# Will this change to a Trainium2 kernel pass its check?

The kernel runs 3 model parts in a row (nomic, lumina, bloom560) on the 8 cores of one Trainium2 chip. It is written with Tile and Bass and kept as a source tree under src/, which a build step joins into one file. The check builds it, runs it in the instruction-level simulator with the race detector on, and compares the outputs with a reference. The source before the change passes.

## The change

~~~diff
--- a/src/bloom/first.py
+++ b/src/bloom/first.py
@@ -5,7 +5,7 @@
 from src.lumina.mod import mod
 def gate_up(k):
     nc, pe, act, dve = k.nc, k.pe, k.act, k.dve
-    x = k.at("l_h2")[:, 0, :].rearrange("p (b j) -> p b j", b=LKB)
+    x = k.at("l_h2_0")[:, 0, :].rearrange("p (b j) -> p b j", b=LKB)
     ps = [k.bank(i)[:, 0:64].rearrange("p (f t) -> p f t", f=FB) for i in range(2)]
     pe.wait(k.free[0], k.free[1])
     for out, w in zip(ps, (k.t["l_gate"], k.t["l_up"])):
--- a/src/common/exchange.py
+++ b/src/common/exchange.py
@@ -1,10 +1,15 @@
 from contextlib import ExitStack
-ALL = [list(range(8))]
-GATHER, ROWS, SCATTER = ("R p c -> S p R c", "repeat"), ("R p c -> S (R p) c", "repeat"), ("R p s f -> s p R f", "rearrange")
+from concourse.libnrt import PhysicalAddress, get_dma_mask_from_physical, logical_to_physical_core_id
+from concourse.mybir import EngineType
+CORES = 8
+ALL = [list(range(CORES))]
+GATHER, SCATTER = ("R p c -> S p R c", "repeat"), ("R p s f -> s p R f", "rearrange")
+FIRST = ("to core 0", None)
 GROUPS = (
-    {"mod": ("l_mod", GATHER), "n_mix": ("n_recv", SCATTER), "z": ("l_zs", GATHER), "y0": ("y0_rows", ROWS)},
-    {"l_mix": ("l_recv", SCATTER), "x16": ("b_x16s", GATHER), "h2": ("l_h2", GATHER), "b_part0": ("b_px", GATHER), "b_mix": ("b_every", GATHER)},
-    {"b_parts": ("b_parts", GATHER), **{f"rs{c}": (f"l_sum{c}", SCATTER) for c in range(3)}, **{f"y1_{c}": (f"y1_rows{c}", ROWS) for c in range(3)}},
+    {"mod": ("l_mod", GATHER), "n_mix": ("n_recv", SCATTER), "z": ("l_zs", GATHER), "y0": ("y0_rows", FIRST)},
+    {"l_mix": ("l_recv", SCATTER), "x16": ("b_x16s", GATHER), **{f"h2_{q}": (f"l_h2_{q}", GATHER) for q in range(4)},
+     "b_part0": ("b_px", GATHER), "b_mix": ("b_every", GATHER)},
+    {"b_parts": ("b_parts", GATHER), **{f"rs{c}": (f"l_sum{c}", SCATTER) for c in range(3)}, **{f"y1_{c}": (f"y1_rows{c}", FIRST) for c in range(3)}},
 )
 class Exchange:
     def __init__(self, k, dram):
@@ -17,9 +22,31 @@
         self.cc = self.stack.enter_context(self.k.tc.collective(replica_groups=ALL, shared_outs=list(self.outs.values()), sems=len(self.outs)))
     def send(self, name, src):
         pattern, form = self.transfers[name][1]
-        out, sem = self.outs[name], self.cc.sems[list(self.transfers).index(name)]
+        out, sem = self._out_and_sem(name)
         inc = self.cc.remote_dma_broadcast_einops(out, src, remote_sem=sem, **{form: pattern})
         self.cc.wait_inc(sem, inc, acquire=[out])
+    def send_to_first(self, name, src):
+        out, sem = self._out_and_sem(name)
+        n = src.shape[0]
+        for arm in self.k.tc.SwitchCoreId([EngineType.Pool]):
+            rank = arm.logical % CORES
+            if rank == 0:
+                self.cc.wait_inc(sem, sum(_mask(arm, r).bit_count() for r in range(1, CORES)), acquire=[out])
+            else:
+                to = _address(arm, 0)
+                self.cc.remote_dma(out[n * rank : n * rank + n, :], src, remote_sem=sem, pid=to.pnc, routing_id=to.rid, dma_engine_mask=_mask(arm, rank))
+    def _out_and_sem(self, name):
+        return self.outs[name], self.cc.sems[list(self.transfers).index(name)]
     def close(self):
         self.stack.close()
+def _physical(arm, rank):
+    return logical_to_physical_core_id(arm.logical - arm.logical % CORES + rank, int(arm) // 128)
+def _address(arm, rank):
+    return PhysicalAddress.from_phys(_physical(arm, rank))
+def _mask(arm, rank):
+    return get_dma_mask_from_physical(_physical(arm, rank), _physical(arm, 0))
+def on_first(k, engine):
+    for arm in k.tc.SwitchCoreId([engine]):
+        if arm.logical % CORES == 0:
+            yield
 
--- a/src/common/plan.py
+++ b/src/common/plan.py
@@ -20,8 +20,8 @@
     second = lumina.work(heads["qT"].at, end(heads))
     low = bloom.persist(end(second))
     third = bloom.work(end(low))
-    h = pack(ring[f"ring{KEPT.stop}"].at, ("l_recv", (128, 8, 192), BF), ("l_h2", (128, 8, 1536), BF))
-    parts = pack(h["l_h2"].at, *((f"l_sum{c}", (128, 8, 512), BF) for c in range(3)))
+    h = pack(ring[f"ring{KEPT.stop}"].at, ("l_recv", (128, 8, 192), BF), *((f"l_h2_{q}", (128, 8, 384), BF) for q in range(4)))
+    parts = pack(h["l_h2_0"].at, *((f"l_sum{c}", (128, 8, 512), BF) for c in range(3)))
     assert end(first) <= ring["ring0"].at and end(third) <= ring[f"ring{KEPT.start}"].at and end(parts) <= SLAB
     out = [const, kept, recv1, recv2, heads, first, second, low, third, ring, h, parts]
     assert sum(map(len, out)) == len(set().union(*out)), "two buffers of one name"
--- a/src/lumina/ffn.py
+++ b/src/lumina/ffn.py
@@ -6,24 +6,24 @@
     k.t["l_units"] = units
     k.t["l_gate"], k.t["l_up"] = (lambda b, f, n=n: units[n][b // 4][:, b % 4, f * 128 : f * 128 + 128] for n in ("gate", "up"))
     k.t["l_down"] = lambda b, o: units["down"][o // 4][:, b, o % 4 * 128 : o % 4 * 128 + 128]
-def tokens(k, b, a):
-    return k.at("l_h2")[:].rearrange("p r (b j) -> p r b j", b=KB)[:, 4 * a : 4 * a + 4, b, :]
 def hidden(k, steps, side):
     nc, pe, act, dve = k.nc, k.pe, k.act, k.dve
-    for f, a in steps:
-        i = a
+    for q, f in steps:
+        i = f % 2
         banks, done = (4 + i, 6 + i), []
+        x = k.at(f"l_h2_{q}")[:].rearrange("p r (b j) -> p b r j", b=KB)
         for bank, w in zip(banks, (k.t["l_gate"], k.t["l_up"])):
+            ps = k.bank(bank)[:, 0:256]
             pe.wait(k.free[bank])
             for b in range(KB):
-                inst = nc.tensor.matmul(k.bank(bank), w(b, f), tokens(k, b, a), start=b == 0, stop=b == KB - 1)
+                inst = nc.tensor.matmul(ps, w(b, f), x[:, b], start=b == 0, stop=b == KB - 1)
             done.append(pe.tick(inst))
             if bank == banks[0]:
-                t = act.do([done[0], k.t.get(f"l_tanh{i}")], nc.scalar.activation, k.at(f"l_tanh{i}")[:], k.bank(bank), TANH, scale=0.5)
-                s = k.free[bank] = k.t[f"l_tanh{i}"] = dve.do([t], nc.vector.scalar_tensor_tensor, k.at(f"l_silu{i}")[:], k.at(f"l_tanh{i}")[:], 1.0, k.bank(bank), ADD, MUL)
+                t = act.do([done[0], k.t.get(f"l_tanh{i}")], nc.scalar.activation, k.at(f"l_tanh{i}")[:], ps, TANH, scale=0.5)
+                s = k.free[bank] = k.t[f"l_tanh{i}"] = dve.do([t], nc.vector.scalar_tensor_tensor, k.at(f"l_silu{i}")[:], k.at(f"l_tanh{i}")[:], 1.0, ps, ADD, MUL)
             next(side, None)
-        cols = slice(512 * a, 512 * a + 512)
-        k.free[banks[1]] = k.t["l_hid"] = dve.do([s, done[1]], nc.vector.scalar_tensor_tensor, k.at("l_hid")[:, f, cols], k.at(f"l_silu{i}")[:], 0.5, k.bank(banks[1]), MUL, MUL)
+        cols = slice(256 * q, 256 * q + 256)
+        k.free[banks[1]] = k.t["l_hid"] = dve.do([s, done[1]], nc.vector.scalar_tensor_tensor, k.at("l_hid")[:, f, cols], k.at(f"l_silu{i}")[:], 0.5, ps, MUL, MUL)
 def down(k, c, side):
     nc, pe, act, dve = k.nc, k.pe, k.act, k.dve
     part = k.at(f"l_part{c % 2}")
@@ -36,8 +36,8 @@
                 inst = nc.tensor.matmul(k.bank(bank), k.t["l_down"](b, 4 * c + i), k.at("l_hid")[:, b, 512 * a : 512 * a + 512], start=b == 0, stop=b == FB - 1)
             done = pe.tick(inst)
             lane, copy = (act, nc.scalar.copy) if a else (dve, nc.vector.tensor_copy)
-            dst = part[:, 4 * a : 4 * a + 4, i, :]
-            k.free[bank] = lane.do([done], copy, dst, k.bank(bank).rearrange("p (r j) -> p r j", r=4))
+            dst = part[:, :, i, 64 * a : 64 * a + 64].rearrange("p r (q j) -> p q r j", q=2)
+            k.free[bank] = lane.do([done], copy, dst, k.bank(bank).rearrange("p (q r j) -> p q r j", q=2, r=8))
             next(side, None)
     k.stream.release(k.t["l_units"]["down"][c], done)
 def rows(k, c):
--- a/src/lumina/oproj.py
+++ b/src/lumina/oproj.py
@@ -4,6 +4,8 @@
 from src.common.norm import Norm
 from src.lumina.config import EPS, KB, OWN
 from src.lumina.mod import mod
+def quarters(ap):
+    return ap.rearrange("p (q j) -> p q j", q=4)
 def transpose_mix(k):
     nc, pe = k.nc, k.pe
     flat = k.at("l_recv")[:].rearrange("p r e -> p (r e)")
@@ -22,7 +24,8 @@
     nc, pe, act, dve = k.nc, k.pe, k.act, k.dve
     keys(k, range(8), 2)
     transpose_mix(k)
-    x, xT, xb, mT = k.at("l_res"), k.at("l_xT"), k.at("l_xb"), k.at("l_mT")
+    x, xT, mT = k.at("l_res"), k.at("l_xT"), k.at("l_mT")
+    xb = k.at("l_xb")[:].rearrange("p q b j -> p b q j")
     w, gate = Weights(k, "l_o", 3, 4, 512), mod(k, 2)
     norm = Norm(k, x, k.at("l_c"), k.at("l_sq"), k.at("l_ln")[:], k.at("l_r")[:], KB, OWN, 3, EPS, (6, 7))
     pe.wait(*k.t["l_mT"].values())
@@ -35,10 +38,10 @@
         if o % 4 == 3:
             w.release(done)
         if o:
-            norm.add(o - 1, xb[:, o - 1, :], cast)
+            norm.add(o - 1, xb[:, o - 1], cast)
         ready = k.free[b] = dve.do([done], nc.vector.scalar_tensor_tensor, x[:, o, :], k.bank(b)[:, 0:OWN], gate[:, o : o + 1], xT[:, o % 6, :], MUL, ADD)
-        cast = act.do([ready], nc.scalar.copy, xb[:, o, :], x[:, o, :])
-    norm.add(KB - 1, xb[:, KB - 1, :], cast)
+        cast = act.do([ready], nc.scalar.copy, xb[:, o], quarters(x[:, o, :]))
+    norm.add(KB - 1, xb[:, KB - 1], cast)
     norm.center(ready)
     k.act.do([], nc.scalar.copy, k.at("b_x16")[:], x[:, 0:8, 0:16])
     dve.wait(norm.rstd())
@@ -48,5 +51,5 @@
     for b in range(KB):
         scaled = dve.tick(nc.vector.scalar_tensor_tensor(c[:, b, :], c[:, b, :], scale[:, b : b + 1], norm.r, MUL, MUL))
         act.wait(scaled)
-        k.t["l_xb"][b] = act.tick(nc.scalar.activation(xb[:, b, :], c[:, b, :], IDENT, bias=shift[:, b : b + 1]))
+        k.t["l_xb"][b] = act.tick(nc.scalar.activation(xb[:, b], quarters(c[:, b, :]), IDENT, bias=shift[:, b : b + 1]))
 
--- a/src/lumina/plan.py
+++ b/src/lumina/plan.py
@@ -19,10 +19,10 @@
     )
     attn = pack(at, ("l_pT0", (128, KT, 512), BF), ("l_pT1", (128, KT, 512), BF), ("b_keys", (128, 16, 2, 4, 64), BF))
     tail = pack(
-        heads, ("l_res", (128, KB, OWN), F32), ("l_xb", (128, KB, OWN), BF), ("l_c", (128, KB, OWN), F32),
-        *((f"l_{n}{i}", (128, 512), F32) for i in range(2) for n in ("tanh", "silu")), ("l_hid", (128, 4, 1024), BF),
+        heads, ("l_res", (128, KB, OWN), F32), ("l_xb", (128, 4, KB, 32), BF), ("l_c", (128, KB, OWN), F32),
+        *((f"l_{n}{i}", (128, 256), F32) for i in range(2) for n in ("tanh", "silu")), ("l_hid", (128, 4, 1024), BF),
     )
-    over = pack(tail["l_tanh0"].at, ("l_mT", (128, KB, OWN), BF), ("l_sq", (128, KB, OWN), BF))
+    over = pack(tail["l_hid"].at, ("l_mT", (128, KB, OWN), BF), ("l_sq", (128, KB, OWN), BF))
     assert tail["l_hid"].end <= attn["b_keys"].at and tail["l_res"].end <= at
     down = pack(attn["b_keys"].at, *((f"l_part{i}", (128, 8, 4, 128), BF) for i in range(2)))
     last = pack(tail["l_c"].at, ("l_yT", (128, KB, OWN), BF), *((f"l_rows{c}", (128, 512), BF) for c in range(CHUNKS)))
--- a/src/nomic/inputs.py
+++ b/src/nomic/inputs.py
@@ -24,9 +24,9 @@
         k.t["n_own"] = sem.tick(nc.sync.dma_start(own[64:80, i, :], x[bass.ds(pid * 16 + 128 * i, 16), :]))
 def load_tables(k):
     nc, sem = k.nc, Load(k.tc, "n_tab")
-    h = nc.scalar.partition_id() // 4
+    h = nc.gpsimd.partition_id() // 4
     cos, sin = k.at("n_cos"), k.at("n_sin")
     for i, hh in enumerate((h, 1 - h)):
-        load_rows(nc.scalar, sem, cos[:, 5 * i : 5 * i + 5, :], k.ins["nomic_cos"], hh, [(0, 4), (4, 5)])
-        k.t["n_tab"] = load_rows(nc.scalar, sem, sin[:, 5 * i : 5 * i + 5, 1, :], k.ins["nomic_sin"], hh, [(0, 4), (4, 5)])
+        load_rows(nc.gpsimd, sem, cos[:, 5 * i : 5 * i + 5, :], k.ins["nomic_cos"], hh, [(0, 4), (4, 5)])
+        k.t["n_tab"] = load_rows(nc.gpsimd, sem, sin[:, 5 * i : 5 * i + 5, 1, :], k.ins["nomic_sin"], hh, [(0, 4), (4, 5)])
 
--- a/src/schedule.py
+++ b/src/schedule.py
@@ -1,10 +1,11 @@
+from concourse.mybir import EngineType
 from src.bloom import attend as b_attend
 from src.bloom import cache, final, first, setup
 from src.bloom import ffn as b_ffn
 from src.common import consts, heads
 from src.common.arena import SLAB
 from src.common.core import Core
-from src.common.exchange import Exchange
+from src.common.exchange import Exchange, on_first
 from src.common.names import BF
 from src.common.plan import loads, whole
 from src.common.section import section
@@ -17,11 +18,11 @@
 from src.nomic import attend, ffn, inputs, oproj, output, qkv
 def nomic(k, ex):
     with section(k, "nomic_qkv"):
+        k.stream.feed(2, k.act)
         inputs.load_x(k)
-        k.stream.feed(2, k.act)
-        inputs.load_tables(k)
         k.nc.scalar.preload_act_table_set(k.EXP_LN)
         consts.fill(k)
+        inputs.load_tables(k)
         consts.load(k)
         heads.fill(k)
         k.stream.feed()
@@ -48,12 +49,13 @@
         fold.bias(k, 6)
         l_inputs.tables(k)
         output.run(k)
-    ex.send("y0", k.at("n_y0")[:].rearrange("p h c -> p (h c)"))
+    ex.send_to_first("y0", k.at("n_y0")[:].rearrange("p h c -> p (h c)"))
 def lumina(k, ex):
     with section(k, "lumina_qkv"):
         l_qkv.run(k)
     y0 = ex.outs["y0"]
     ex.next_group()
+    store_own_y0(k)
     store_y0(k, y0)
     with section(k, "lumina_attention"):
         setup.load(k)
@@ -62,8 +64,10 @@
     ex.send("l_mix", k.at("l_mix")[:])
     with section(k, "lumina_oproj"):
         l_oproj.run(k)
-    ex.send("h2", k.at("l_xb")[:].rearrange("p b c -> p (b c)"))
-    ex.send("x16", k.at("b_x16")[:].rearrange("p b t -> p (b t)"))
+    for q in range(4):
+        ex.send(f"h2_{q}", k.at("l_xb")[:, q, :, :].rearrange("p b j -> p (b j)"))
+        if q == 0:
+            ex.send("x16", k.at("b_x16")[:].rearrange("p b t -> p (b t)"))
     with section(k, "bloom_keys"):
         setup.run(k, 1)
         cache.keys(k, range(8, 16), 2)
@@ -74,15 +78,17 @@
         l_ffn.hidden(k, [(0, 0)], iter(()))
         first.down(k)
     ex.send("b_part0", k.at("b_part0")[:].rearrange("p b t -> p (b t)"))
+    steps = [(q, f) for q in range(4) for f in range(4)][1:]
     with section(k, "lumina_hidden1"):
-        l_ffn.hidden(k, [(0, 1)], iter(()))
+        l_ffn.hidden(k, steps[:2], iter(()))
         side = b_attend.steps(k)
-        l_ffn.hidden(k, [(1, 0), (1, 1), (2, 0), (2, 1)], side)
-        assert next(side, True), "bloom's attention has steps left"
+        l_ffn.hidden(k, steps[2:9], side)
+        for _ in side:
+            pass
     ex.send("b_mix", k.at("b_mix")[:])
     with section(k, "lumina_hidden2"):
         side = b_ffn.steps(k)
-        l_ffn.hidden(k, [(3, 0), (3, 1)], side)
+        l_ffn.hidden(k, steps[9:], side)
         for _ in side:
             pass
     ex.next_group()
@@ -100,15 +106,24 @@
 def finish(k, ex, c):
     with section(k, f"lumina_rows{c}"):
         l_ffn.rows(k, c)
-    ex.send(f"y1_{c}", k.at(f"l_rows{c}")[:])
-    rows = ex.outs[f"y1_{c}"].rearrange("(r h j) c -> r h j c", r=8, h=2)
+    ex.send_to_first(f"y1_{c}", k.at(f"l_rows{c}")[:])
+    rows, out = ex.outs[f"y1_{c}"].rearrange("(r h j) c -> r h j c", r=8, h=2), k.outs[1][:, 512 * c : 512 * c + 512]
     for h in range(2):
-        k.nc.sync.dma_start(k.outs[1][512 * h : 512 * h + 512, 512 * c : 512 * c + 512].rearrange("(r j) c -> r j c", r=8), rows[:, h, :, :])
+        k.nc.scalar.dma_start(out[512 * h : 512 * h + 64, :], k.at(f"l_rows{c}")[64 * h : 64 * h + 64, :])
+    for _ in on_first(k, EngineType.SP):
+        for h in range(2):
+            k.nc.sync.dma_start(out[512 * h + 64 : 512 * h + 512, :].rearrange("(r j) c -> r j c", r=7), rows[1:, h, :, :])
+def store_own_y0(k):
+    out, y0 = k.outs[0], k.at("n_y0")
+    for h in range(2):
+        k.nc.scalar.dma_start(out[256 + 512 * h : 320 + 512 * h, :], y0[0:64, h, :])
+        k.nc.scalar.dma_start(out[128 * h : 128 * h + 16, :], y0[64:80, h, :])
 def store_y0(k, rows):
     rows, out = rows.rearrange("(r j) (h c) -> r j h c", r=8, h=2), k.outs[0]
-    for h in range(2):
-        k.nc.scalar.dma_start(out[256 + 512 * h : 768 + 512 * h, :].rearrange("(r j) c -> r j c", r=8), rows[:, 0:64, h, :])
-        k.nc.scalar.dma_start(out[128 * h : 128 * h + 128, :].rearrange("(r j) c -> r j c", r=8), rows[:, 64:80, h, :])
+    for _ in on_first(k, EngineType.SP):
+        for h in range(2):
+            k.nc.sync.dma_start(out[320 + 512 * h : 768 + 512 * h, :].rearrange("(r j) c -> r j c", r=7), rows[1:, 0:64, h, :])
+            k.nc.sync.dma_start(out[128 * h + 16 : 128 * h + 128, :].rearrange("(r j) c -> r j c", r=7), rows[1:, 64:80, h, :])
 def run(tc, ins, outs):
     nc = tc.nc
     base = (nc.sbuf_base + 31) // 32 * 32
~~~

## Review

No result has been printed yet; the diff alters the exchanges, the l_h2 buffers, the order of hidden steps and the output stores. In src/lumina/plan.py the diff edits the pack calls of tail and over. What are the offsets and neighbours of l_res, l_xb, l_c, l_tanh0, l_hid, l_mT and l_part there?

~~~text
$ cat -n src/lumina/plan.py | sed -n '1,60p'
1	from src.common.arena import end, pack
2	from src.common.names import BF, F32
3	from src.common.stream import matrix
4	from src.lumina.config import KB, KT, OWN
5	CHUNKS = 3
6	def persist(at):
7	    return pack(
8	        at, ("l_cond", (128, 2, 12), F32), ("l_c12", (128, 12), BF), ("l_own", (128, 9), F32), ("l_mod", (128, 8, 9), F32), ("l_scale", (128, 2, 12), F32),
9	        ("l_shift", (128, 12), BF), ("l_w", (128, 6, 576), BF), ("l_wt", (128, 576), F32), ("l_bias", (33, 576), BF), ("l_ones", (33, 128), BF),
10	        ("l_xT", (128, 6, OWN), BF), ("l_ln", (128, OWN), F32), ("l_r", (128, OWN), F32),
11	    )
12	def work(heads, at):
13	    front = pack(
14	        at, ("l_c6", (128, 6, OWN), F32), ("l_sq6", (128, 6, OWN), BF), ("l_z", (128, 6, OWN), BF),
15	        ("l_cos", (128, KT, 32), BF), ("l_sin", (128, KT, 32), BF), ("l_gain", (128, 2, 64), BF), ("l_tabs", (128, 2, 2, KT, 64), BF),
16	        *((f"l_{n}{i}", s, t) for i in range(2) for n, s, t in (
17	            ("raw", (128, 6, 64), BF), ("ra", (128, 6, 64), BF), ("rb", (128, 6, 64), BF), ("rot", (128, 6, 64), BF),
18	            ("sqh", (128, 6, 64), BF), ("ss", (128, 6), F32), ("lnh", (128, 6), F32), ("rs", (128, 6), F32))),
19	    )
20	    attn = pack(at, ("l_pT0", (128, KT, 512), BF), ("l_pT1", (128, KT, 512), BF), ("b_keys", (128, 16, 2, 4, 64), BF))
21	    tail = pack(
22	        heads, ("l_res", (128, KB, OWN), F32), ("l_xb", (128, KB, OWN), BF), ("l_c", (128, KB, OWN), F32),
23	        *((f"l_{n}{i}", (128, 512), F32) for i in range(2) for n in ("tanh", "silu")), ("l_hid", (128, 4, 1024), BF),
24	    )
25	    over = pack(tail["l_tanh0"].at, ("l_mT", (128, KB, OWN), BF), ("l_sq", (128, KB, OWN), BF))
26	    assert tail["l_hid"].end <= attn["b_keys"].at and tail["l_res"].end <= at
27	    down = pack(attn["b_keys"].at, *((f"l_part{i}", (128, 8, 4, 128), BF) for i in range(2)))
28	    last = pack(tail["l_c"].at, ("l_yT", (128, KB, OWN), BF), *((f"l_rows{c}", (128, 512), BF) for c in range(CHUNKS)))
29	    return {**front, **attn, **tail, **over, **down, **last}
30	def loads_mod(ins):
31	    w = ins["lumina_w_mod"]
32	    return [("l_wmod", (128, 4, 384), [(0, w[u * 512 : u * 512 + 512, c * 384 : c * 384 + 384])]) for c in range(3) for u in range(3)]
33	def loads(ins):
34	    qkv = []
35	    for u in range(4):
36	        rows = slice(u * 384, u * 384 + 384)
37	        qkv.append(("l_qkv", (128, 3, 576), [(192 * i, ins[f"lumina_w_{n}"][rows, :]) for i, n in enumerate("kvq")]))
38	    ffn = [unit for n in ("gate", "up", "down") for unit in matrix(f"l_{n}", ins[f"lumina_w_{n}"], 4, 512)]
39	    return qkv, matrix("l_o", ins["lumina_w_o"], 4, 512), ffn
~~~

The tail and over packs of lumina are one half of the placement; the other half is the whole-kernel plan. How does src/common/plan.py place l_recv, l_h2 and the parts against ring, heads and bloom's work?

~~~text
$ cat -n src/common/plan.py | sed -n '1,60p'
1	from src.bloom import plan as bloom
2	from src.common.arena import SLAB, end, pack
3	from src.common.names import BF, F32
4	from src.lumina import plan as lumina
5	from src.nomic import plan as nomic
6	SLOTS, KEPT = 28, range(9, 21)
7	def whole():
8	    const = pack(0, ("ident", (128, 128), BF), ("ones", (128, 128), BF), ("rows", (128, 128), BF), ("table", (128, 128), F32), ("eps", (128, 2), F32))
9	    kept = lumina.persist(end(const))
10	    recv1 = pack(end(kept), ("l_zs", (128, 8, 768), BF), ("n_recv", (96, 8, 160), BF))
11	    recv2 = pack(
12	        end(kept), ("b_x16s", (128, 8, 128), F32), ("b_px", (128, 8, 128), F32), ("b_every", (128, 8, 16), BF), ("l_mix", (128, 8, 192), BF), ("b_parts", (128, 8, 128), F32),
13	    )
14	    heads = pack(
15	        max(end(recv1), end(recv2)), ("qT", (128, 3, 1024), BF), ("kT", (128, 3, 1280), BF), ("v", (128, 10, 3, 65), BF),
16	        *((f"{n}{i}", s, t) for i in range(2) for n, s, t in (("part", (128, 4, 3), F32), ("negm", (128, 4), BF), ("recip", (128, 4), F32))),
17	    )
18	    ring = pack(SLAB - SLOTS * 4096, *((f"ring{i}", (128, 2048), BF) for i in range(SLOTS)))
19	    first = nomic.work(end(heads))
20	    second = lumina.work(heads["qT"].at, end(heads))
21	    low = bloom.persist(end(second))
22	    third = bloom.work(end(low))
23	    h = pack(ring[f"ring{KEPT.stop}"].at, ("l_recv", (128, 8, 192), BF), ("l_h2", (128, 8, 1536), BF))
24	    parts = pack(h["l_h2"].at, *((f"l_sum{c}", (128, 8, 512), BF) for c in range(3)))
25	    assert end(first) <= ring["ring0"].at and end(third) <= ring[f"ring{KEPT.start}"].at and end(parts) <= SLAB
26	    out = [const, kept, recv1, recv2, heads, first, second, low, third, ring, h, parts]
27	    assert sum(map(len, out)) == len(set().union(*out)), "two buffers of one name"
28	    return {**const, **kept, **recv1, **recv2, **heads, **first, **second, **low, **third, **ring, **h, **parts}
29	def loads(ins):
30	    n_qkv, n_o, n_ffn = nomic.loads(ins)
31	    l_qkv, l_o, l_ffn = lumina.loads(ins)
32	    return n_qkv + lumina.loads_mod(ins) + n_o + n_ffn[:18] + l_qkv + n_ffn[18:], l_o + l_ffn + bloom.loads(ins)
~~~

The edits in src/lumina/oproj.py re-lay l_xb, while the over pack moves l_mT and l_sq. In what order are l_mT, l_sq, l_xb and l_c written and read in the projection, and with which waits?

~~~text
$ cat -n src/lumina/oproj.py | sed -n '1,60p'
1	from src.bloom.cache import keys
2	from src.common.linear import Weights, project
3	from src.common.names import ADD, BF, IDENT, MUL
4	from src.common.norm import Norm
5	from src.lumina.config import EPS, KB, OWN
6	from src.lumina.mod import mod
7	def transpose_mix(k):
8	    nc, pe = k.nc, k.pe
9	    flat = k.at("l_recv")[:].rearrange("p r e -> p (r e)")
10	    k.t["l_mT"] = {}
11	    for g in range(3):
12	        ps = k.bank(g, BF)[:, 0:512]
13	        pe.wait(k.free[g])
14	        for i in range(4):
15	            b = 4 * g + i
16	            inst = nc.tensor.transpose(ps[:, i * 128 : i * 128 + 128], flat[:, b * 128 : b * 128 + 128], k.ident)
17	        done = pe.tick(inst)
18	        lane, copy = (k.act, nc.scalar.copy) if g == 1 else (k.dve, nc.vector.tensor_copy)
19	        lane.wait(done)
20	        k.free[g] = k.t["l_mT"][g] = lane.tick(copy(k.at("l_mT")[:, 4 * g : 4 * g + 4, :].rearrange("p b c -> p (b c)"), ps))
21	def run(k):
22	    nc, pe, act, dve = k.nc, k.pe, k.act, k.dve
23	    keys(k, range(8), 2)
24	    transpose_mix(k)
25	    x, xT, xb, mT = k.at("l_res"), k.at("l_xT"), k.at("l_xb"), k.at("l_mT")
26	    w, gate = Weights(k, "l_o", 3, 4, 512), mod(k, 2)
27	    norm = Norm(k, x, k.at("l_c"), k.at("l_sq"), k.at("l_ln")[:], k.at("l_r")[:], KB, OWN, 3, EPS, (6, 7))
28	    pe.wait(*k.t["l_mT"].values())
29	    for o in range(KB):
30	        if o % 4 == 0:
31	            w.take()
32	        b = o % 2
33	        pe.wait(k.free[b])
34	        done = pe.tick(project(k, k.bank(b)[:, 0:OWN], w, o % 4 * 128, lambda i: mT[:, i, :], KB))
35	        if o % 4 == 3:
36	            w.release(done)
37	        if o:
38	            norm.add(o - 1, xb[:, o - 1, :], cast)
39	        ready = k.free[b] = dve.do([done], nc.vector.scalar_tensor_tensor, x[:, o, :], k.bank(b)[:, 0:OWN], gate[:, o : o + 1], xT[:, o % 6, :], MUL, ADD)
40	        cast = act.do([ready], nc.scalar.copy, xb[:, o, :], x[:, o, :])
41	    norm.add(KB - 1, xb[:, KB - 1, :], cast)
42	    norm.center(ready)
43	    k.act.do([], nc.scalar.copy, k.at("b_x16")[:], x[:, 0:8, 0:16])
44	    dve.wait(norm.rstd())
45	    act.wait(norm.summed)
46	    scale, shift, c = k.at("l_scale")[:, 1, :], mod(k, 3), norm.c
47	    k.t["l_xb"] = {}
48	    for b in range(KB):
49	        scaled = dve.tick(nc.vector.scalar_tensor_tensor(c[:, b, :], c[:, b, :], scale[:, b : b + 1], norm.r, MUL, MUL))
50	        act.wait(scaled)
51	        k.t["l_xb"][b] = act.tick(nc.scalar.activation(xb[:, b, :], c[:, b, :], IDENT, bias=shift[:, b : b + 1]))
~~~

By the diff, l_mT now starts where l_hid does and l_sq follows l_mT; n_y0 is newly read after lumina_qkv by store_own_y0. Hazards named: n_y0 overwritten before its reads end, l_hid over l_mT. Where does n_y0 lie?

~~~text
$ cat -n src/nomic/plan.py | sed -n '1,60p'
1	from src.common.arena import end, pack
2	from src.common.names import BF, F32
3	from src.common.stream import matrix
4	from src.nomic.config import FB, KB, KT, OWN, QT
5	def work(at):
6	    keep = pack(at, ("n_own", (80, 2, 768), BF), ("n_ownT", (128, KB, OWN), BF))
7	    front = pack(
8	        end(keep), ("n_cos", (128, KT, 32), BF), ("n_sin", (128, KT, 2, 32), BF), *((f"n_{n}{i}", (128, 6, 64), BF) for i in range(2) for n in ("raw", "ra", "rb", "rot")),
9	        ("n_xT", (128, KB, KT * 128), BF), ("n_x0", (128, 5, 768), BF), ("n_x1", (128, 5, 768), BF),
10	    )
11	    attn = pack(end(keep), ("n_mix", (128, QT, 192), BF), ("n_send", (96, 8, OWN), BF), ("n_pT0", (128, KT, 384), BF), ("n_pT1", (128, KT, 384), BF))
12	    tail = pack(
13	        attn["n_pT0"].at, ("n_res", (128, KB, OWN), F32), ("n_ln", (128, OWN), F32), ("n_r", (128, OWN), F32), ("n_y0T", (128, KB, OWN), BF), ("n_y0", (80, 2, 768), BF),
14	        ("n_c", (128, KB, OWN), F32), ("n_sq", (128, KB, OWN), BF), ("n_xb", (128, KB, OWN), BF),
15	        ("n_hid", (128, FB, OWN), BF), *((f"n_{n}{i}", (128, 3, OWN), F32) for i in range(2) for n in ("tanh", "silu")),
16	    )
17	    return {**keep, **front, **attn, **tail}
18	def loads(ins):
19	    qkv = []
20	    for u in range(2):
21	        rows = slice(u * 384, u * 384 + 384)
22	        qkv.append(("n_qkv", (128, 3, 576), [(192 * i, ins[f"nomic_w_{n}"][rows, :]) for i, n in enumerate("kvq")]))
23	    ffn = []
24	    for c in range(3):
25	        for n in ("gate", "up"):
26	            ffn += matrix(f"n_{n}", ins[f"nomic_w_{n}"][:, c * 1024 : c * 1024 + 1024], 2, 1024)
27	    return qkv, matrix("n_o", ins["nomic_w_o"], 8, 256, 96), ffn + matrix("n_down", ins["nomic_w_down"], 8, 256)
~~~

n_y0 lies behind n_y0T in the nomic tail, in the area that lumina's work shares. How does the arena place tiles with overlapping bytes?

~~~text
$ grep -rnE . src/common/arena.py
1:from src.common.names import BF, F32
2:SLAB = 212_736
3:BYTES = {BF: 2, F32: 4}
4:class Buffer:
5:    def __init__(self, at, shape, dtype):
6:        self.at, self.shape, self.dtype = at, shape, dtype
7:        n = BYTES[dtype]
8:        for s in shape[1:]:
9:            n *= s
10:        self.end = at + (n + 31) // 32 * 32
11:def pack(at, *rows):
12:    out = {}
13:    for name, shape, dtype in rows:
14:        out[name] = Buffer(at, list(shape), dtype)
15:        at = out[name].end
16:    assert at <= SLAB, f"{name} ends at {at}"
17:    return out
18:def end(plan):
19:    return max(b.end for b in plan.values())
20:class Arena:
21:    def __init__(self, nc, base, plan):
22:        self.nc, self.base, self.plan = nc, base, plan
23:        self.tensors, self.used = {}, {}
24:        self.psum = [nc.alloc_psum_tensor(f"banks{i}", [128, 1024], F32) for i in range(0, 8, 2)]
25:        self.bank_free = [None] * 8
26:    def at(self, name):
27:        if name not in self.tensors:
28:            b = self.plan[name]
29:            self.tensors[name] = self.nc.alloc_sbuf_tensor_at(name, b.shape, b.dtype, offset=self.base + b.at)
30:        self.used[name] = self.tensors[name]
31:        return self.used[name]
32:    def bank(self, i, dtype=F32, n=1):
33:        self.used[f"banks{i // 2}"] = self.psum[i // 2]
34:        ap = self.psum[i // 2][:, i % 2 * 512 : (i % 2 + n) * 512]
35:        return ap if dtype == F32 else ap.bitcast(dtype)
~~~

Arena tiles lie at fixed offsets. Nomic's work and lumina's front both start at end(heads), and store_own_y0 reads n_y0 after lumina_qkv. Which values do the size constants of the plans have?

~~~text
$ grep -rnE '\b(OWN|QT|KT|KB|FB|LKB|EPS|S)\b.*=' src
src/bloom/config.py:16:B, D, FF, S = 16, 1024, 4096, 512
src/bloom/config.py:17:KB = D // 128
src/bloom/config.py:18:EPS = 1e-5
src/bloom/setup.py:11:    dist = pool.do([pool.now], nc.gpsimd.iota, bias[:].rearrange("p (j n) -> p j n", j=4), [[-1, 4], [-4, 128]], base=S, channel_multiplier=0, allow_small_or_imprecise_dtypes=True)
src/nomic/config.py:8:KB = D // 128
src/nomic/config.py:9:FB = FF // 128
src/nomic/config.py:11:QT, KT = 5, 10
src/nomic/config.py:12:OWN = 160
src/nomic/config.py:13:EPS = 1e-5
src/nomic/output.py:8:        ps = k.bank(b, BF)[0:80, 0 : KB * 128].rearrange("p (b c) -> p b c", b=KB)
src/nomic/qkv.py:9:    ps = k.bank(b, BF)[:, 0 : KB * 128].rearrange("p (b c) -> p b c", b=KB)
src/nomic/qkv.py:35:    k.t[f"n_raw{t}"] = act.tick(nc.scalar.copy(raw[:, 0 : 6 if t < QT else 3, :].rearrange("p (n h) e -> p n (h e)", h=3), src))
src/nomic/qkv.py:60:        ps = k.bank(b, BF)[:, 0 : KB * 80].rearrange("p (b c) -> p b c", b=KB)
src/lumina/config.py:13:KB = D // 128
src/lumina/config.py:14:FB = 4
src/lumina/config.py:16:QT = KT = 8
src/lumina/config.py:17:OWN = 128
src/lumina/config.py:18:EPS = 1e-6
~~~

Whether n_y0 survives lumina_qkv depends on the tiles that this section writes. Which tiles does l_qkv.run write, at which steps?

~~~text
$ cat -n src/lumina/qkv.py | sed -n '1,80p'
1	from src.common.names import ADD, EXP, LN, MUL, SQUARE, X
2	from src.common.rotary import rotate
3	from src.lumina.config import EPS, HEADS, KT
4	def project_tile(k, t):
5	    nc, pe, act = k.nc, k.pe, k.act
6	    b0, w = 2 * (t % 2), k.at("l_w")
7	    both = k.bank(b0, n=2)
8	    pe.wait(k.free[b0], k.free[b0 + 1])
9	    for n in range(2):
10	        cols, out = slice(288 * n, 288 * n + 288), both[:, 224 + 288 * n : 512 + 288 * n]
11	        nc.tensor.matmul(out, k.at("l_ones")[:], k.at("l_bias")[:, cols], start=True, stop=False)
12	        for i in range(6):
13	            inst = nc.tensor.matmul(out, k.at("l_zs")[:, t, i * 128 : i * 128 + 128], w[:, i, cols], start=False, stop=i == 5)
14	    done = pe.tick(inst)
15	    i = t % 2
16	    kq = both[:, 224:800].rearrange("p (n c) -> p n c", c=192)[:, 0::2, :]
17	    act.wait(done, k.t.get(f"l_ss_free{i}"), k.t.get(f"l_raw_free{i}"))
18	    k.t[f"l_sq{t}"] = act.tick(nc.scalar.activation(k.at(f"l_sqh{i}")[:].rearrange("p (n h) e -> p n (h e)", h=3), kq, SQUARE))
19	    k.t[f"l_raw{t}"] = act.tick(nc.scalar.copy(k.at(f"l_raw{i}")[:].rearrange("p (n h) e -> p n (h e)", h=3), kq))
20	    k.free[b0] = k.free[b0 + 1] = act.tick(nc.scalar.copy(k.at("v")[:, t, :, 0:64], both[:, 416:608].rearrange("p (h e) -> p h e", h=HEADS)))
21	def rotate_tile(k, t):
22	    nc, act, dve, pool, i = k.nc, k.act, k.dve, k.pool, t % 2
23	    ss, ln, rs = k.at(f"l_ss{i}"), k.at(f"l_lnh{i}"), k.at(f"l_rs{i}")
24	    k.t[f"l_ss_free{i}"] = summed = dve.do([k.t[f"l_sq{t}"]], nc.vector.tensor_reduce, ss[:], k.at(f"l_sqh{i}")[:], X, ADD)
25	    done = act.do([summed], nc.scalar.activation, ln[:], ss[:], LN, scale=1.0 / 64, bias=k.eps[EPS])
26	    scale = act.do([done, k.t.get(f"l_rs_free{i}")], nc.scalar.activation, rs[:], ln[:], EXP, scale=-0.5)
27	    for n in range(2):
28	        rows = slice(3 * n, 3 * n + 3)
29	        raw, a, b = (k.at(f"l_{name}{i}")[:, rows, :] for name in ("raw", "ra", "rb"))
30	        tabs = k.at("l_tabs")[:, n]
31	        done = rotate(k, raw, a, b, a, tabs[:, 0, t, :], tabs[:, 1, t, :], 3, "(i two)", k.t[f"l_raw{t}"], k.t.get(f"l_rs_free{i}"))
32	    k.t[f"l_raw_free{i}"] = done
33	    a, rot = k.at(f"l_ra{i}"), k.at(f"l_rot{i}")
34	    k.t[f"l_rot{t}"] = k.t[f"l_rs_free{i}"] = pool.do(
35	        [done, scale, k.t.get(f"l_rot_free{i}"), pool.now], nc.gpsimd.tensor_tensor, rot[:], a[:], rs[:].unsqueeze(2).to_broadcast([128, 6, 64]), MUL)
36	def transpose_heads(k, t):
37	    nc, pe, b = k.nc, k.pe, 4 + t % 2
38	    ps = k.bank(b, k.at("l_rot0").dtype)[0:64, 0:768].rearrange("p (h c) -> p h c", h=6)
39	    pe.wait(k.t[f"l_rot{t}"], k.free[b])
40	    for h in range(6):
41	        inst = nc.tensor.transpose(ps[:, h, :], k.at(f"l_rot{t % 2}")[:, h, :], k.ident)
42	    done = k.t[f"l_rot_free{t % 2}"] = pe.tick(inst)
43	    keys = k.dve.do([done], nc.vector.tensor_copy, k.at("kT")[0:64, :, t * 128 : t * 128 + 128], ps[:, 0:3, :])
44	    k.t["heads"] = k.free[b] = k.act.do([done, keys], nc.scalar.copy, k.at("qT")[0:64, :, t * 128 : t * 128 + 128], ps[:, 3:6, :])
45	def run(k):
46	    k.pe.wait(k.t["l_w"], k.t["l_bias"], k.t["l_ones"])
47	    for t in range(KT + 2):
48	        if t < KT:
49	            project_tile(k, t)
50	        if t > 1:
51	            transpose_heads(k, t - 2)
52	        if t < KT:
53	            rotate_tile(k, t)
~~~

QT is 5 and OWN 160, so on the printed plans n_y0 and l_ra1 to l_rs1 share bytes, and lines 18 to 35 of src/lumina/qkv.py write these before store_own_y0 reads. The pages in docs may state how overlapping tensors at fixed offsets are treated. Do they say what the check does with a read of a tensor whose bytes were rewritten under another name?

~~~text
$ grep -rnE 'alloc_sbuf_tensor_at|overlap|another tensor|stale|bad read|unwritten|uninitiali' docs
(library or docs, not printed)
~~~

The offset of n_y0 rests on D of nomic, which the earlier listing of constants did not show. What are D and FF in the three configs?

~~~text
$ grep -rnE '^[A-Z, ]+ = [0-9]|^D|LKB|^HEADS' src
src/bloom/first.py:4:from src.lumina.config import KB as LKB
src/bloom/first.py:8:    x = k.at("l_h2")[:, 0, :].rearrange("p (b j) -> p b j", b=LKB)
src/bloom/first.py:13:            for b in range(LKB):
src/bloom/first.py:14:                inst = nc.tensor.matmul(out[:, f, :], w(b, f), x[:, b, 0:16], start=b == 0, stop=b == LKB - 1)
src/bloom/config.py:16:B, D, FF, S = 16, 1024, 4096, 512
src/bloom/config.py:18:EPS = 1e-5
src/common/arena.py:2:SLAB = 212_736
src/common/plan.py:6:SLOTS, KEPT = 28, range(9, 21)
src/nomic/config.py:1:HEADS4 = ("core_b", "hbm")
src/nomic/config.py:7:T, D, FF = 1280, 768, 3072
src/nomic/config.py:10:HEADS = 3
src/nomic/config.py:11:QT, KT = 5, 10
src/nomic/config.py:12:OWN = 160
src/nomic/config.py:13:EPS = 1e-5
src/nomic/ffn.py:7:GROUP = 3
src/nomic/qkv.py:4:AHEAD = 3
src/lumina/config.py:12:T, D, FF = 1024, 1536, 4096
src/lumina/config.py:14:FB = 4
src/lumina/config.py:15:HEADS = 3
src/lumina/config.py:17:OWN = 128
src/lumina/config.py:18:EPS = 1e-6
src/lumina/plan.py:5:CHUNKS = 3
~~~

The docs grep pointed to lines 154 to 160 of docs/trainium-docs/programming-models/02-tile.md, the first of them on aliases from alloc_sbuf_tensor_at; D is 768 for nomic, so KB is 6 there, and n_y0, (80, 2, 768) in BF, spans 3072 bytes. What do those lines say of ordering and of reads of a replaced alias?

~~~text
$ cat -n docs/trainium-docs/programming-models/02-tile.md | sed -n '146,166p'
(library or docs, not printed)
~~~

By line 154 of the Tile page, tensors that alloc_sbuf_tensor_at put on shared bytes under different names count as aliases, and outside the body of a critical section with done= and at its edges their accesses are kept in order as if they overlapped in a single tensor; the store, traced after the section, would follow the overwrite. Do words about liveness, tensors freed, ownership of bytes or reading never-written memory turn up a check for a stale alias in the library?

~~~text
$ grep -rnE '(raise|class) .*([Ss]tale|[Uu]nwritten|[Uu]ninit|[Dd]ead|[Oo]verlap|[Ii]nvalid[A-Z]?\w*[Rr]ead|[Ll]iveness|[Oo]wner)|uninitialized_read|InvalidRead|read of (unwritten|freed|dead)|reads? (unwritten|memory|bytes) (that|of)' lib/concourse
(library or docs, not printed)
~~~

The stub lib/concourse/bass_interp_rust.pyi names check_uninitialized_reads at lines 453 to 465. What does it say on bytes of another tensor?

~~~text
$ grep -rnE 'uninitialized|tensor'"'"'s|wrote last|last wrote|belongs to|tensor that|stale|poison' lib/concourse/bass_interp_rust.pyi
(library or docs, not printed)
~~~

The stub line 462 showed that reads of unwritten bytes or of another tensor's bytes raise by default. The offsets put n_y0 under tiles that lumina_qkv writes before store_own_y0. Does the check stop at that read?

## Verdict

1. The change makes y0 a one-way send to core 0; store_own_y0, after l_qkv.run, reads n_y0 from SBUF. Before, store_y0 read y0_rows, where all eight cores' rows had arrived, so n_y0 was dead after its send.
2. Nomic's work and lumina's front start at end(heads). n_y0: keep 3072 + 1920 = 4992; n_mix 1920, n_send 2560 give n_pT0 at 9472; n_res 3840, n_ln and n_r 640 each, n_y0T 1920 give 16512 to 19584.
3. Lumina front: 3072 + 1536 + 1536 + 512 + 512 + 256 + 4096 = 11520; set 0 takes five 768-byte tiles plus three of 32, so set 1 starts at 15456. l_ra1 is 16224 to 16992, l_rb1 to 17760, l_rot1 to 18528, l_sqh1 to 19296.
4. src/lumina/qkv.py lines 18 to 35 write these for odd t. Outside the body of a critical section with done= and at its edges, Tile keeps accesses to such aliases (alloc_sbuf_tensor_at, shared bytes, different names) in order as if they overlapped in a single tensor, so the store, traced after the section, follows the overwrite. The stub (lines 453 to 465) says a read of another tensor's bytes raises by default. This weighs most and fires.
5. l_hid over l_mT and l_sq: l_hid waits for done[1] on PE, after the projections that read l_mT; Norm's readers stay open.
6. Open: mask fabric rules of the one-way sends, side banks, Pool table loads, partial outputs on other cores.

Forecast: bad read.

## The check

~~~text
tile_stack_nomic_lumina_bloom560.py: 44 modules, 1530 lines
E   concourse.bass_interp.WorkerFailure: Worker process crashed during simulation: 2 (exit code 1), 3 (exit code 1), 4 (exit code 1), 5 (exit code 1), 6 (exit code 1), 7 (exit code 1), 8 (exit code 1)
E   Worker 2 raised RuntimeError: Attempt to read data for sbuf tensor timed_kernel/n_y0_2433 (id: 102) accessed memory that's potentially conflicting with
E     - timed_kernel/l_ra1_3048 (debug: Some(OpDebugInfo(OpDebugInfoData { op_name: None, tensorizer_id: None, filename: Some("tile_stack_nomic_lumina_bloom560.py"), lineno: Some(39), bass_funcname: Some("common_arena__Arena.at"), kernel_name: Some("test_tile_stack_nomic_lumina_bloom560:timed_kernel"), 
E     - timed_kernel/l_rb1_3049 (debug: Some(OpDebugInfo(OpDebugInfoData { op_name: None, tensorizer_id: None, filename: Some("tile_stack_nomic_lumina_bloom560.py"), lineno: Some(39), bass_funcname: Some("common_arena__Arena.at"), kernel_name: Some("test_tile_stack_nomic_lumina_bloom560:timed_kernel"), 
E     - timed_kernel/l_rot1_3061 (debug: Some(OpDebugInfo(OpDebugInfoData { op_name: None, tensorizer_id: None, filename: Some("tile_stack_nomic_lumina_bloom560.py"), lineno: Some(39), bass_funcname: Some("common_arena__Arena.at"), kernel_name: Some("test_tile_stack_nomic_lumina_bloom560:timed_kernel"), 
E    [len(self.mem_ids) = 191]
E   caused by RuntimeError: in instruction I-3443: OpDebugInfo(OpDebugInfoData { op_name: None, tensorizer_id: None, filename: Some("tile_stack_nomic_lumina_bloom560.py"), lineno: Some(1501), bass_funcname: Some("schedule__store_own_y0"), kernel_name: Some("test_tile_stack_nomic_lumina_bloom560:timed_kernel"), 
E   (The other workers' errors are in this exception's `raised`, and on stderr.)
1 failed
~~~

## Finding the cause

The message names n_y0 read by store_own_y0 against l_ra1, l_rb1 and l_rot1, which answers the question: the check stops at that read. Do the errors in check.log name any other reader or tensor than these?

~~~text
$ grep -rnE 'raised|Attempt to read|bass_funcname: Some\("schedule|Race|DeadlockException' check.log
17:RuntimeError: in instruction I-3443: OpDebugInfo(OpDebugInfoData { op_name: None, tensorizer_id: None, filename: Some("tile_stack_nomic_lumina_bloom560.py"), lineno: Some(1501), bass_funcname: Some("schedule__store_own_y0"), kernel_name: Some("test_tile_stack_nomic_lumina_bloom560:
33:RuntimeError: Attempt to read data for sbuf tensor timed_kernel/n_y0_2433 (id: 102) accessed memory that's potentially conflicting with
39:RuntimeError: in instruction I-3443: OpDebugInfo(OpDebugInfoData { op_name: None, tensorizer_id: None, filename: Some("tile_stack_nomic_lumina_bloom560.py"), lineno: Some(1501), bass_funcname: Some("schedule__store_own_y0"), kernel_name: Some("test_tile_stack_nomic_lumina_bloom560:
55:RuntimeError: Attempt to read data for sbuf tensor timed_kernel/n_y0_2433 (id: 102) accessed memory that's potentially conflicting with
61:RuntimeError: in instruction I-3443: OpDebugInfo(OpDebugInfoData { op_name: None, tensorizer_id: None, filename: Some("tile_stack_nomic_lumina_bloom560.py"), lineno: Some(1501), bass_funcname: Some("schedule__store_own_y0"), kernel_name: Some("test_tile_stack_nomic_lumina_bloom560:
77:RuntimeError: Attempt to read data for sbuf tensor timed_kernel/n_y0_2433 (id: 102) accessed memory that's potentially conflicting with
83:RuntimeError: in instruction I-3443: OpDebugInfo(OpDebugInfoData { op_name: None, tensorizer_id: None, filename: Some("tile_stack_nomic_lumina_bloom560.py"), lineno: Some(1501), bass_funcname: Some("schedule__store_own_y0"), kernel_name: Some("test_tile_stack_nomic_lumina_bloom560:
99:RuntimeError: Attempt to read data for sbuf tensor timed_kernel/n_y0_2433 (id: 102) accessed memory that's potentially conflicting with
105:RuntimeError: in instruction I-3443: OpDebugInfo(OpDebugInfoData { op_name: None, tensorizer_id: None, filename: Some("tile_stack_nomic_lumina_bloom560.py"), lineno: Some(1501), bass_funcname: Some("schedule__store_own_y0"), kernel_name: Some("test_tile_stack_nomic_lumina_bloom560
121:RuntimeError: Attempt to read data for sbuf tensor timed_kernel/n_y0_2433 (id: 102) accessed memory that's potentially conflicting with
127:RuntimeError: in instruction I-3443: OpDebugInfo(OpDebugInfoData { op_name: None, tensorizer_id: None, filename: Some("tile_stack_nomic_lumina_bloom560.py"), lineno: Some(1501), bass_funcname: Some("schedule__store_own_y0"), kernel_name: Some("test_tile_stack_nomic_lumina_bloom560
143:RuntimeError: Attempt to read data for sbuf tensor timed_kernel/n_y0_2433 (id: 102) accessed memory that's potentially conflicting with
[cut]
~~~

The faulty store reads n_y0 after lumina_qkv; one mend is to move it ahead of that section. Which lines of the changed src/schedule.py surround store_own_y0 and the send of y0, to be moved exactly?

~~~text
$ cat -n src/schedule.py | sed -n '44,72p'
44	        k.nc.scalar.preload_act_table_set(k.EXP_LN)
45	        z.run(k)
46	    ex.send("z", k.at("l_z")[:].rearrange("p b c -> p (b c)"))
47	    with section(k, "nomic_rows"):
48	        l_inputs.load(k)
49	        fold.bias(k, 6)
50	        l_inputs.tables(k)
51	        output.run(k)
52	    ex.send_to_first("y0", k.at("n_y0")[:].rearrange("p h c -> p (h c)"))
53	def lumina(k, ex):
54	    with section(k, "lumina_qkv"):
55	        l_qkv.run(k)
56	    y0 = ex.outs["y0"]
57	    ex.next_group()
58	    store_own_y0(k)
59	    store_y0(k, y0)
60	    with section(k, "lumina_attention"):
61	        setup.load(k)
62	        cache.load(k)
63	        l_attend.run(k)
64	    ex.send("l_mix", k.at("l_mix")[:])
65	    with section(k, "lumina_oproj"):
66	        l_oproj.run(k)
67	    for q in range(4):
68	        ex.send(f"h2_{q}", k.at("l_xb")[:, q, :, :].rearrange("p b j -> p (b j)"))
69	        if q == 0:
70	            ex.send("x16", k.at("b_x16")[:].rearrange("p b t -> p (b t)"))
71	    with section(k, "bloom_keys"):
72	        setup.run(k, 1)
~~~

Moved there, the store needs n_y0 whole just after the send. Which lines of src/ write n_y0 in the output file before the y0 send?

~~~text
$ grep -rnE . src/nomic/output.py
1:from src.common.names import BF
2:from src.nomic.config import KB
3:def run(k):
4:    nc, pe = k.nc, k.pe
5:    y0T, y0 = k.at("n_y0T"), k.at("n_y0")
6:    for h in range(2):
7:        b = 4 + h
8:        ps = k.bank(b, BF)[0:80, 0 : KB * 128].rearrange("p (b c) -> p b c", b=KB)
9:        pe.wait(k.t["n_y0T"][KB - 1], k.free[b])
10:        for i in range(KB):
11:            inst = nc.tensor.transpose(ps[:, i, :], y0T[:, i, 80 * h : 80 * h + 80], k.ident)
12:        done = pe.tick(inst)
13:        lane, copy = (k.act, nc.scalar.copy) if h else (k.dve, nc.vector.tensor_copy)
14:        lane.wait(done)
15:        k.free[b] = lane.tick(copy(y0[:, h, :], ps.rearrange("p b c -> p (b c)")))
~~~

Lines 17 to 143 of check.log name the same read in store_own_y0 on n_y0; output.py writes n_y0 in section nomic_rows, ahead of line 52, so n_y0 is whole at line 53. Does the kernel pass when the store is issued ahead of the lumina_qkv section?

The message names n_y0, read by store_own_y0, against l_ra1, l_rb1 and l_rot1. The change added store_own_y0(k) at line 58 of src/schedule.py, after l_qkv.run at line 55. In the plans n_y0 lies 16512 to 19584 bytes past end(heads): 9472 + 3840 + 640 + 640 + 1920, then 3072. Lumina's second set starts at 15456, so l_ra1 begins at 16224 and l_rot1 ends at 18528. lumina_qkv writes those tiles for odd t, and the DMA, traced after the section, found their bytes in n_y0. Before the change the store read y0_rows in DRAM, and n_y0 was dead after its send. Tracing the store before the section is one way to read n_y0 in time.

~~~diff
--- a/src/schedule.py
+++ b/src/schedule.py
@@ -51,11 +51,11 @@
         output.run(k)
     ex.send_to_first("y0", k.at("n_y0")[:].rearrange("p h c -> p (h c)"))
 def lumina(k, ex):
+    store_own_y0(k)
     with section(k, "lumina_qkv"):
         l_qkv.run(k)
     y0 = ex.outs["y0"]
     ex.next_group()
-    store_own_y0(k)
     store_y0(k, y0)
     with section(k, "lumina_attention"):
         setup.load(k)
~~~

The build likely accepts the kernel, the store reads n_y0 before lumina_qkv, whose accesses to the aliases wait for that DMA, and the check likely passes. The open risk is a later fault that the first one hid, such as the one-way counts.

~~~text
tile_stack_nomic_lumina_bloom560.py: 44 modules, 1530 lines
Relative error of output 0 in the simulator: 3.198e-03
Relative error of output 1 in the simulator: 3.837e-03
Relative error of output 2 in the simulator: 5.371e-03
1 passed
~~~

The fix was run again with one part left out at a time (lines of the changed kernel):
- src/schedule.py:54: needed; without it: E   AssertionError: relative error 3.536481e-01 > 2e-2 in output 0
- src/schedule.py:58: needed; without it: E   concourse.bass_interp.WorkerFailure: Worker process crashed during simulation: 1 (exit code 1), 2 (exit code 1), 3 (exit code 1), 4 (exit code 1), 5 (exit code 1), 6 (exit code 1), 7 (exit code 1)

## Why

In src/schedule.py the change placed store_own_y0, which reads n_y0 from SBUF, after the lumina_qkv section. By the pack calls in src/nomic/plan.py and src/lumina/plan.py, n_y0 covers bytes 16512 to 19584 past end(heads), while l_ra1, l_rb1 and l_rot1 together cover 16224 to 18528; lines 29 to 35 of src/lumina/qkv.py fill all three for odd t. The check stopped at the read in store_own_y0 and named these tiles. With the call moved ahead of lumina_qkv, and nothing else altered, the kernel passed. Keeping the late call as well brought back a crash, whose printed line names no tile.

In these runs the store from n_y0 failed when traced after lumina_qkv and held when traced before it, where the y0 send also stood before the change and in the version that passed.

Read before the verdict: src/lumina/plan.py:1-60, src/common/plan.py:1-60, src/lumina/oproj.py:1-60, src/nomic/plan.py:1-60, src/lumina/qkv.py:1-80, docs/trainium-docs/programming-models/02-tile.md:146-166.
